# Will this change to a Trainium2 kernel pass its check?

The kernel runs 3 model parts in a row (fnetb, mingru, cerebras) on the 8 cores of one Trainium2 chip. It is written with Tile and Bass and kept as a source tree under src/, which a build step joins into one file. The check builds it, runs it in the instruction-level simulator with the race detector on, and compares the outputs with a reference. The source before the change passes.

## The change

~~~diff
--- a/src/cerebras/keys.py
+++ b/src/cerebras/keys.py
@@ -11,11 +11,9 @@
             i, part = divmod(self.n, 3)
             w, at = c.stream.use(f"key{i}"), 4 + self.n % 4
             bank = ring.take(c, at)
-            for q in (0, 1):
-                for s in (0, 1):
-                    to = bank[:, 256 * q : 256 * q + 256].rearrange("p (f s n) -> p s f n", f=2, s=2)[:, s]
-                    lhsT = w[:, 2 * part + q, 128 * s : 128 * s + 128]
-                    ins = c.PE.matmul(to, lhsT=lhsT, rhs=c.mem["ident"][:].rearrange("p (f n) -> p f n", f=2), start=True, stop=True)
+            for s in range(4):
+                to = bank[:].rearrange("p (f s n) -> p s f n", f=4, s=4)[:, s]
+                ins = c.PE.matmul(to, lhsT=w[:, part, 128 * s : 128 * s + 128], rhs=c.mem["ident"][:].rearrange("p (f n) -> p f n", f=4), start=True, stop=True)
             v = c.pe.by(ins)
             c.holds(c.pe, bank, c.mem["ident"], c.stream.by_name[f"key{i}"].tensor)
             if part == 2:
--- a/src/cerebras/mix.py
+++ b/src/cerebras/mix.py
@@ -10,10 +10,10 @@
     c, mem, out = core, core.mem, core.bank[1]
     wait(c.PE, c.dve, ready)
     waits(c.PE, [t.now for t in c.cached])
-    for q in range(96):
-        for s in (0, 1):
-            lhsT, rhs = mem["values"][:, q, 128 * s : 128 * s + 128], mem["weights_t"][:, s, 2 * q : 2 * q + 2]
-            ins = c.PE.matmul(out[:, 2 * q : 2 * q + 2], lhsT=lhsT, rhs=rhs, start=False, stop=q == 95 and s == 1, skip_group_check=True)
+    for q in range(48):
+        for s in range(4):
+            lhsT, rhs = mem["values"][:, q, 128 * s : 128 * s + 128], mem["weights_t"][:, s, 4 * q : 4 * q + 4]
+            ins = c.PE.matmul(out[:, 4 * q : 4 * q + 4], lhsT=lhsT, rhs=rhs, start=False, stop=q == 47 and s == 3, skip_group_check=True)
     wait(c.DVE, c.pe, c.pe.by(ins))
     v = c.dve.by(c.DVE.tensor_copy(mem["mix_t"][:], out[:, 0:192]))
     c.holds(c.pe, *c.names("new_v", "spread", "values", "weights_t"), out)
--- a/src/cerebras/plan.py
+++ b/src/cerebras/plan.py
@@ -1,27 +1,27 @@
 from src.common.arena import BF, F32
 TENSORS = {
     "v_bias": ("const", 5440, (1, 384), BF), "o_bias": ("const", 6208, (1, 192), BF), "ones32": ("const", 6592, (128, 1), F32),
-    "parity": ("const", 6624, (128, 192), BF),
-    "flipped_keys": ("keys", 0, (128, 192, 128), BF), "values": ("values", 0, (128, 96, 256), BF),
+    "quarter": ("const", 6624, (128, 192), BF),
+    "flipped_keys": ("keys", 0, (128, 192, 128), BF), "values": ("values", 0, (128, 48, 512), BF),
     "row_in": ("act", 16896, (64, 768), BF), "rows_in": ("act", 23040, (64, 768), BF), "stat_in": ("act", 39584, (64, 8), F32),
-    "raw_in": ("act", 39616, (64, 12), F32), "all_mix": ("act", 25728, (128, 8, 192), BF),
+    "raw_in": ("act", 39616, (64, 12), F32), "all_mix": ("act", 26112, (128, 8, 192), BF),
     "all_x": ("act", 18432, (128, 8, 102), F32), "x_sent": ("act", 29600, (128, 102), F32), "h_t": ("act", 3072, (128, 12, 64), BF), "q_t": ("act", 4608, (128, 192), BF),
-    "k_t": ("act", 4992, (128, 192), BF), "qk": ("act", 5376, (128, 192), F32), "new_v": ("act", 24576, (64, 384), BF),
-    "spread": ("act", 25344, (64, 3, 64), BF), "scores": ("act", 0, (128, 192), F32), "weights": ("act", 768, (64, 384), F32),
-    "twice": ("act", 23040, (64, 3, 2, 128), BF), "weights_t": ("act", 37728, (128, 2, 192), BF), "mix_t": ("act", 38496, (128, 192), BF),
-    "x_own": ("act", 28800, (128, 192), F32), "end_bias": ("act", 30368, (1, 192), BF),
+    "k_t": ("act", 4992, (128, 192), BF), "qk": ("act", 5376, (128, 192), F32), "new_v": ("act", 36608, (64, 384), BF),
+    "spread": ("act", 37376, (64, 3, 64), BF), "scores": ("act", 0, (128, 192), F32), "weights": ("act", 768, (64, 384), F32),
+    "fourfold": ("act", 23040, (64, 3, 4, 128), BF), "weights_t": ("act", 34656, (128, 4, 192), BF), "mix_t": ("act", 36192, (128, 192), BF),
+    "x_own": ("act", 37760, (128, 192), F32), "end_bias": ("act", 30368, (1, 192), BF),
     "x_slice": ("act", 30752, (128, 192), BF), "peak": ("act", 31136, (64, 16), F32), "y_own": ("act", 31200, (128, 192), BF),
     "wide_rows": ("act", 31584, (128, 1536), BF), "h2_t": ("act", 0, (128, 12, 128), BF), "hidden3": ("act", 3072, (128, 6, 128), BF),
     **{f"all_hidden{n}": ("act", 6144 + 4096 * n, (128, 8, 256), BF) for n in range(3)}, "all_y": ("act", 0, (128, 8, 192), BF),
 }
-def two_by_two(source):
-    return source.rearrange("b h s e -> (b h s e)").rearrange("(q p x) -> p q x", p=128, x=256)
+def by_fours(source):
+    return source.rearrange("b h s e -> (b h s e)").rearrange("(q p x) -> p q x", p=128, x=512)
 def keys(ins, first, last):
-    source = two_by_two(ins["cerebras_k_past"])
-    return [(f"key{i}", source[:, 6 * i : 6 * i + 6, :], (128, 6, 256), 2) for i in range(first, last)]
+    source = by_fours(ins["cerebras_k_past"])
+    return [(f"key{i}", source[:, 3 * i : 3 * i + 3, :], (128, 3, 512), 2) for i in range(first, last)]
 def values(ins, tensor, first, last, key):
-    source = two_by_two(ins["cerebras_v_past"])
-    return [(f"value{i}", source[:, 6 * i : 6 * i + 6, :], tensor, tensor[:, 6 * i : 6 * i + 6, :], key) for i in range(first, last)]
+    source = by_fours(ins["cerebras_v_past"])
+    return [(f"value{i}", source[:, 3 * i : 3 * i + 3, :], tensor, tensor[:, 3 * i : 3 * i + 3, :], key) for i in range(first, last)]
 def heads(ins):
     fours = lambda name: ins[name].rearrange("(k c p) d -> k p c d", p=128, c=4)
     return [(f"c{n}{k}", fours(f"cerebras_w_{n}")[k], (128, 4, 384), 2) for n in "qkv" for k in range(3)]
--- a/src/cerebras/prepare.py
+++ b/src/cerebras/prepare.py
@@ -2,10 +2,11 @@
 def build(core):
     c, V, mem = core, core.DVE, core.mem
     V.memset(mem["ones32"][:], 1.0)
-    v = c.dve.by(V.memset(mem["parity"][:], 0.0))
+    v = c.dve.by(V.memset(mem["quarter"][:], 0.0))
     wait(V, c.dve, v)
-    on = mem["parity"][:].rearrange("p (q f) -> p q f", f=2)
-    V.memset(on[0:64, :, 0], 1.0)
-    c.dve.by(V.memset(on[64:128, :, 1], 1.0))
-    c.holds(c.dve, *c.names("ones32", "parity"))
+    on = mem["quarter"][:].rearrange("p (q f) -> p q f", f=4)
+    for f in range(4):
+        ins = V.memset(on[32 * f : 32 * f + 32, :, f], 1.0)
+    c.dve.by(ins)
+    c.holds(c.dve, *c.names("ones32", "quarter"))
 
--- a/src/cerebras/weights.py
+++ b/src/cerebras/weights.py
@@ -15,10 +15,10 @@
     r, w = softmax.exponentials(c, c.bank[3][0:64, 0:384], c.bank[2][0:64, 0:3], mem["weights"], peak, ready, SCALE)
     wait(c.DVE, c.dve, r)
     wait(c.ACT, c.dve, r)
-    out, source = mem["twice"], mem["weights"][:].rearrange("p (i s n) -> p i s n", i=3, s=2)
+    out, source = mem["fourfold"], mem["weights"][:].rearrange("p (i s n) -> p i s n", i=3, s=4)
     for i in range(3):
-        to = out[:, i].rearrange("p s (f n) -> p s f n", f=2)
-        inp = source[:, i].unsqueeze(2).broadcast_to([64, 2, 2, 64])
+        to = out[:, i].rearrange("p s (f n) -> p s f n", f=4)
+        inp = source[:, i].unsqueeze(2).broadcast_to([64, 4, 4, 32])
         if i == 2:
             a = c.act.by(c.ACT.activation(to, inp, COPY, scale=peak[:, 6 + i : 7 + i]))
         else:
@@ -34,14 +34,16 @@
     c, mem = core, core.mem
     wait(c.PE, c.dve, d)
     wait(c.PE, c.act, a)
-    for s in (0, 1):
-        for i in range(3):
-            to = c.bank[0][:, 192 * s : 192 * s + 192].rearrange("p (b h) -> p h b", h=3)[:, i]
-            ins = c.PE.matmul(to, lhsT=mem["twice"][:, i, s, :], rhs=mem["ident"][0:64, 0:64], start=True, stop=True)
-    wait(c.DVE, c.pe, c.pe.by(ins))
-    mask = mem["parity"][:].unsqueeze(1).broadcast_to([128, 2, 192])
-    v = c.dve.by(c.DVE.tensor_tensor(mem["weights_t"][:], c.bank[0][:, 0:384].rearrange("p (s f) -> p s f", s=2), mask, op=A.mult))
-    c.holds(c.pe, *c.names("twice", "ident"), c.bank[0])
-    c.holds(c.dve, *c.names("weights_t", "parity"), c.bank[0])
+    mask = mem["quarter"][:].unsqueeze(1).broadcast_to([128, 2, 192])
+    for half, bank in enumerate((c.bank[0], c.bank[3])):
+        for s in (0, 1):
+            for i in range(3):
+                to = bank[:, 192 * s : 192 * s + 192].rearrange("p (b h) -> p h b", h=3)[:, i]
+                ins = c.PE.matmul(to, lhsT=mem["fourfold"][:, i, 2 * half + s, :], rhs=mem["ident"][0:64, 0:64], start=True, stop=True)
+        wait(c.DVE, c.pe, c.pe.by(ins))
+        out = mem["weights_t"][:, 2 * half : 2 * half + 2, :]
+        v = c.dve.by(c.DVE.tensor_tensor(out, bank[:, 0:384].rearrange("p (s f) -> p s f", s=2), mask, op=A.mult))
+    c.holds(c.pe, *c.names("fourfold", "ident"), c.bank[0], c.bank[3])
+    c.holds(c.dve, *c.names("weights_t", "quarter"), c.bank[0], c.bank[3])
     return v
 
~~~

## Review

The diff moves new_v, spread, weights_t, mix_t, x_own and all_mix in the act region of src/cerebras/plan.py, and enlarges fourfold and weights_t. Which other tensors in src/ are placed in the act region, and at which offsets and shapes?

~~~text
$ grep -rnE '"act", ?[0-9]|\("act"|"const", [0-9]' src
src/common/shared.py:3:    "xt0": ("act", 0, (128, 2, 6, 128), BF), "xt1": ("act", 3072, (128, 2, 6, 128), BF), "hidden": ("act", 6144, (128, 12, 256), BF),
src/common/shared.py:4:    "send": ("act", 12288, (128, 768), BF), "rows": ("act", 13824, (128, 768), BF), "keep": ("act", 15360, (128, 768), BF),
src/common/shared.py:5:    **{f"recv{e}": ("act", 16896 + 1536 * e, (128, 768), BF) for e in range(4)},
src/common/shared.py:6:    "stat": ("act", 39424, (128, 8), F32), "raw": ("act", 39456, (128, 12), F32), "spare": ("act", 39520, (128, 8), F32),
src/common/shared.py:7:    "square_sums": ("act", 39552, (128, 2), F32),
src/common/consts.py:5:    "ident32": ("const", 0, (128, 128), F32), "ident": ("const", 512, (128, 128), BF), "ones": ("const", 1984, (1, 128), BF), "hello": ("const", 2240, (128, 16), BF),
src/common/columns.py:5:PLAN = {"cols": ("const", 1024, (128, 112), F32), "vecs": ("const", 1472, (112, 128), BF)}
src/fnetb/plan.py:7:    "wide": ("values", LATER + 9216, (128, 768), F32), "gain_row": ("act", 23040, (1, 768), BF), "bias_row": ("act", 24576, (1, 768), BF),
src/fnetb/plan.py:8:    "down_bias": ("const", 2304, (1, 768), BF),
src/mingru/plan.py:9:    "carry": ("values", LATER + 23264, (128, 2, 6), F32), "step_t": ("act", 35680, (12, 128), F32), "steps_t": ("act", 31584, (12, 8, 128), F32), "opened": ("act", 3072, (128, 2, 256), BF),
src/mingru/plan.py:10:    "forget_bias": ("const", 5376, (128, 12), F32), "out_bias": ("const", 3840, (1, 768), BF),
src/cerebras/plan.py:3:    "v_bias": ("const", 5440, (1, 384), BF), "o_bias": ("const", 6208, (1, 192), BF), "ones32": ("const", 6592, (128, 1), F32),
src/cerebras/plan.py:4:    "parity": ("const", 6624, (128, 192), BF),
src/cerebras/plan.py:6:    "row_in": ("act", 16896, (64, 768), BF), "rows_in": ("act", 23040, (64, 768), BF), "stat_in": ("act", 39584, (64, 8), F32),
src/cerebras/plan.py:7:    "raw_in": ("act", 39616, (64, 12), F32), "all_mix": ("act", 25728, (128, 8, 192), BF),
src/cerebras/plan.py:8:    "all_x": ("act", 18432, (128, 8, 102), F32), "x_sent": ("act", 29600, (128, 102), F32), "h_t": ("act", 3072, (128, 12, 64), BF), "q_t": ("act", 4608, (128, 192), BF),
src/cerebras/plan.py:9:    "k_t": ("act", 4992, (128, 192), BF), "qk": ("act", 5376, (128, 192), F32), "new_v": ("act", 24576, (64, 384), BF),
src/cerebras/plan.py:10:    "spread": ("act", 25344, (64, 3, 64), BF), "scores": ("act", 0, (128, 192), F32), "weights": ("act", 768, (64, 384), F32),
src/cerebras/plan.py:11:    "twice": ("act", 23040, (64, 3, 2, 128), BF), "weights_t": ("act", 37728, (128, 2, 192), BF), "mix_t": ("act", 38496, (128, 192), BF),
src/cerebras/plan.py:12:    "x_own": ("act", 28800, (128, 192), F32), "end_bias": ("act", 30368, (1, 192), BF),
src/cerebras/plan.py:13:    "x_slice": ("act", 30752, (128, 192), BF), "peak": ("act", 31136, (64, 16), F32), "y_own": ("act", 31200, (128, 192), BF),
src/cerebras/plan.py:14:    "wide_rows": ("act", 31584, (128, 1536), BF), "h2_t": ("act", 0, (128, 12, 128), BF), "hidden3": ("act", 3072, (128, 6, 128), BF),
src/cerebras/plan.py:15:    **{f"all_hidden{n}": ("act", 6144 + 4096 * n, (128, 8, 256), BF) for n in range(3)}, "all_y": ("act", 0, (128, 8, 192), BF),
~~~

Among the act placements written in one-line form, steps_t at 31584 and step_t at 35680 of src/mingru/plan.py reach the bytes of the new weights_t at 34656. Hazards: shared act bytes, lost waits on those bytes, doubled staging or PSUM writes, bank 3 reuse, and weight layout. Which lines of src/ name the moved tensors or their new neighbours?

~~~text
$ grep -rnE 'steps?_t\b|x_own|new_v|"spread"|weights_t|mix_t|all_mix|"twice"|parity|row_in|rows_in|x_sent|wide_rows|"spare"' src
src/schedule.py:126:    v = c.links.fan_out(c.links.rows, c.mem["row_in"][:], lambda r: keep[64 * (r % 2) : 64 * (r % 2) + 64, :])
src/schedule.py:129:    c.holds(c.pool, *c.names("keep", "row_in", "x_slice"))
src/common/shared.py:6:    "stat": ("act", 39424, (128, 8), F32), "raw": ("act", 39456, (128, 12), F32), "spare": ("act", 39520, (128, 8), F32),
src/common/exchange.py:18:        self.rows, self.slices = tick("rows_in"), tick("slices_in")
src/common/ready.py:7:    core.dve.by(core.DVE.memset(core.mem["spare"][:], 0.0))
src/common/ready.py:8:    core.holds(core.dve, core.mem["spare"])
src/common/ready.py:10:    c, spare = core, core.mem["spare"]
src/mingru/plan.py:9:    "carry": ("values", LATER + 23264, (128, 2, 6), F32), "step_t": ("act", 35680, (12, 128), F32), "steps_t": ("act", 31584, (12, 8, 128), F32), "opened": ("act", 3072, (128, 2, 256), BF),
src/mingru/carry.py:25:    v = c.dve.by(c.DVE.tensor_copy(mem["step_t"][:], bank[0:12, 0:128]))
src/mingru/carry.py:28:    c.links.gather(c.links.ends, mem["steps_t"][:], mem["step_t"][:])
src/mingru/carry.py:30:    c.holds(c.dve, mem["step_t"])
src/mingru/carry.py:31:    c.holds(c.pool, mem["step_t"])
src/mingru/carry.py:37:        ins = c.PE.transpose(bank[:, 12 * r : 12 * r + 12], mem["steps_t"][:, r, :], mem["ident32"][0:12, 0:12])
src/mingru/carry.py:38:    c.holds(c.pe, mem["steps_t"], mem["ident32"], bank)
src/cerebras/mix.py:8:        c.PE.matmul(to, lhsT=mem["new_v"][:, 128 * i : 128 * i + 128], rhs=mem["spread"][:, i, :], start=i == 0, stop=False, skip_group_check=True)
src/cerebras/mix.py:15:            lhsT, rhs = mem["values"][:, q, 128 * s : 128 * s + 128], mem["weights_t"][:, s, 2 * q : 2 * q + 2]
src/cerebras/mix.py:18:    v = c.dve.by(c.DVE.tensor_copy(mem["mix_t"][:], out[:, 0:192]))
src/cerebras/mix.py:19:    c.holds(c.pe, *c.names("new_v", "spread", "values", "weights_t"), out)
src/cerebras/mix.py:20:    c.holds(c.dve, mem["mix_t"], out)
src/cerebras/mix.py:26:    c.links.gather(c.links.mix, mem["all_mix"][:], mem["mix_t"][:])
src/cerebras/mix.py:27:    c.holds(c.pool, mem["mix_t"], mem["all_mix"])
src/cerebras/intake.py:6:    c, x = core, core.mem["row_in"]
src/cerebras/intake.py:22:            ins = c.PE.matmul(c.bank[h][:, 64 * i : 64 * i + 64], lhsT=mem["rows_in"][:, at : at + 128], rhs=mem["ident"][0:64, 0:64], start=True, stop=True)
src/cerebras/intake.py:31:    c.holds(c.pe, *c.names("rows_in", "ident"), c.bank[0], c.bank[1])
src/cerebras/widen.py:7:    c, mem, x, rows = core, core.mem, core.mem["all_x"], core.mem["wide_rows"]
src/cerebras/widen.py:27:            ins = c.PE.matmul(c.bank[j][:, 128 * i : 128 * i + 128], lhsT=mem["wide_rows"][:, at : at + 128], rhs=mem["ident"][:], start=True, stop=True)
src/cerebras/widen.py:37:    c.holds(c.pe, *c.names("wide_rows", "ident"), *c.bank[0:4])
src/cerebras/plan.py:4:    "parity": ("const", 6624, (128, 192), BF),
src/cerebras/plan.py:6:    "row_in": ("act", 16896, (64, 768), BF), "rows_in": ("act", 23040, (64, 768), BF), "stat_in": ("act", 39584, (64, 8), F32),
src/cerebras/plan.py:7:    "raw_in": ("act", 39616, (64, 12), F32), "all_mix": ("act", 25728, (128, 8, 192), BF),
src/cerebras/plan.py:8:    "all_x": ("act", 18432, (128, 8, 102), F32), "x_sent": ("act", 29600, (128, 102), F32), "h_t": ("act", 3072, (128, 12, 64), BF), "q_t": ("act", 4608, (128, 192), BF),
src/cerebras/plan.py:9:    "k_t": ("act", 4992, (128, 192), BF), "qk": ("act", 5376, (128, 192), F32), "new_v": ("act", 24576, (64, 384), BF),
src/cerebras/plan.py:10:    "spread": ("act", 25344, (64, 3, 64), BF), "scores": ("act", 0, (128, 192), F32), "weights": ("act", 768, (64, 384), F32),
src/cerebras/plan.py:11:    "twice": ("act", 23040, (64, 3, 2, 128), BF), "weights_t": ("act", 37728, (128, 2, 192), BF), "mix_t": ("act", 38496, (128, 192), BF),
src/cerebras/plan.py:12:    "x_own": ("act", 28800, (128, 192), F32), "end_bias": ("act", 30368, (1, 192), BF),
src/cerebras/plan.py:14:    "wide_rows": ("act", 31584, (128, 1536), BF), "h2_t": ("act", 0, (128, 12, 128), BF), "hidden3": ("act", 3072, (128, 6, 128), BF),
src/cerebras/finish.py:7:    v = c.dve.by(c.DVE.tensor_tensor(mem["y_own"][:], c.bank[0][:, 0:192], mem["x_own"][:], op=A.add))
src/cerebras/finish.py:10:    c.holds(c.dve, *c.names("x_own", "y_own"), c.bank[0])
src/cerebras/weights.py:18:    out, source = mem["twice"], mem["weights"][:].rearrange("p (i s n) -> p i s n", i=3, s=2)
src/cerebras/weights.py:28:        s = c.dve.by(c.DVE.tensor_scalar(mem["spread"][:, i, :], mem["ident"][0:64, 0:64], peak[:, 12 + i : 13 + i], None, op0=A.mult))
(56 lines in all)
~~~

The first listing gave offsets but not the rule that guards overlapping bytes. The diff imports from src.common.arena and calls holds. Which lines of src/common define the arena, its placement, holds and names?

~~~text
$ grep -rnE '^ *(def|class) |^from|^import' src/common
src/common/sums.py:1:from src.common.tick import wait
src/common/sums.py:2:def product(core, s, terms):
src/common/sums.py:12:def copy(core, s, out, counts):
src/common/sums.py:21:def send(core, e, counts):
src/common/sums.py:30:def receive(core, e):
src/common/sums.py:38:def share(core, e, xt, ready):
src/common/flip.py:1:from concourse import mybir
src/common/flip.py:2:from src.common.tick import wait
src/common/flip.py:5:def gained(core, act, out, piece, gain, bias):
src/common/flip.py:11:def flip(core, xt, counts, gain, bias=None):
src/common/norm.py:1:from concourse import mybir
src/common/norm.py:2:from src.common.rsqrt import rsqrt
src/common/norm.py:3:from src.common.tick import wait
src/common/norm.py:6:def halves(core):
src/common/norm.py:8:def stats(core, pieces, eps, centred, ready=(), keep=None, of=""):
src/common/norm.py:25:def aggregate(core, raw, eps, centred, of=""):
src/common/norm.py:38:def on_dve(core, out, piece, centred, of=""):
src/common/norm.py:43:def on_act(core, out, piece, centred, of=""):
src/common/norm.py:46:def scale(core, pieces, centred, counted, of=""):
src/common/arena.py:1:from concourse import mybir
src/common/arena.py:5:class Arena:
src/common/arena.py:6:    def __init__(self, nc):
src/common/arena.py:11:    def place(self, name, region, offset, shape, dtype=BF):
src/common/arena.py:21:    def plan(self, table):
src/common/arena.py:24:    def __getitem__(self, name):
src/common/core.py:1:from src.common.arena import Arena
src/common/core.py:2:from src.common.columns import Columns
src/common/core.py:3:from src.common.exchange import Links
src/common/core.py:4:from src.common.stream import Stream
src/common/core.py:5:from src.common.tick import Tick
src/common/core.py:6:class Core:
src/common/core.py:7:    def __init__(self, tc, ins, outs):
src/common/core.py:28:    def section(self, name):
src/common/core.py:30:    def holds(self, tick, *tensors):
src/common/core.py:33:    def names(self, *names):
src/common/core.py:35:class Section:
src/common/core.py:36:    def __init__(self, core, name):
src/common/core.py:38:    def __enter__(self):
src/common/core.py:45:    def __exit__(self, *error):
src/common/stream.py:1:from src.common.arena import REGION
(108 lines in all)
~~~

The greps listed these users: src/mingru/carry.py gathers step_t into steps_t, src/cerebras/mix.py gathers mix_t into all_mix, and src/schedule.py line 126 fans out keep into row_in. The class Arena is in src/common/arena.py. Around src/schedule.py line 126: in which order do mingru and cerebras stages run?

~~~text
$ cat -n src/schedule.py | sed -n '85,164p'
85	    flipped = flip(c, mem["xt1"], scaled, mingru.GAIN)
86	    warm(c, 12)
87	    ready = sums.share(c, 1, mem["xt1"], flipped)
88	    c.links.to_root(0, lambda r: gather[128 * r : 128 * r + 128, :], mem["keep"][:])
89	    c.holds(c.pool, mem["keep"], gather)
90	    c.holds(c.dve, mem["keep"])
91	    c.holds(c.act, mem["keep"])
92	    preload(c, F.Sigmoid)
93	    gates.forget_and_feed(c, mem["xt1"], 0, ready[0])
94	    begun = sides.begin(c, mem["xt1"])
95	    gates.forget_and_feed(c, mem["xt1"], 1, ready[1])
96	    joined = carry.join(c, scan.ends(c))
97	    sided = sides.end(c, mem["xt1"], begun)
98	    carry.exchange(c, joined)
99	    c.stream.pump()
100	    prepared = trail.prepare(c, sided)
101	    c.keys.flip("aaaaaaaaaaaa")
102	    counts = trail.trail(c, carry.combine(c, carry.receive(c)), prepared)
103	    warm(c, 10)
104	    c.stream.pump()
105	    product = lambda s: out.product(c, s, "go", 6, lambda f: (c.dve, counts[s, f]), "out_bias")
106	    sums.send(c, 2, product(1))
107	    product(0)
108	def gated_part(c):
109	    mem = c.mem
110	    c.keys.flip("aaaaaa")
111	    summed = sums.receive(c, 2)
112	    c.stream.pump()
113	    ready = turn_over(c, 2, summed, mingru.EPS, False, mem["xt0"], mingru.MLP_GAIN, keep=mem["keep"], flips="aaaa", idle=12)
114	    counts = gated.up(c, mem["xt0"], ready)
115	    c.stream.pump()
116	    product = lambda s: out.product(c, s, "md", 8, lambda f: (c.dve, counts[f // 2, s]))
117	    sums.send(c, 3, product(1))
118	    product(0)
119	def hand_over(c):
120	    summed = sums.receive(c, 3)
121	    a, d = sums.copy(c, 0, c.mem["keep"], [n for _, n in summed])
122	    wait(c.POOL, c.act, a)
123	    wait(c.POOL, c.dve, d)
124	    keep = c.mem["keep"]
125	    c.stream.pump()
126	    v = c.links.fan_out(c.links.rows, c.mem["row_in"][:], lambda r: keep[64 * (r % 2) : 64 * (r % 2) + 64, :])
127	    c.marks["rows"] = (c.pool, v)
128	    c.sliced = c.links.fan_out(c.links.slices, c.mem["x_slice"][:], lambda r: keep[:, 192 * (r % 4) : 192 * (r % 4) + 192])
129	    c.holds(c.pool, *c.names("keep", "row_in", "x_slice"))
130	    return v
131	def attention(c, arrived, gather):
132	    mem = c.mem
133	    prepare.build(c)
134	    c.links.to_root(1, lambda r: gather[128 * r : 128 * r + 128, :], mem["keep"][:])
135	    c.holds(c.pool, mem["keep"])
136	    c.stream.pump()
137	    while c.keys.n < BANKS:
138	        c.keys.flip("ad"[c.keys.n % 2])
139	        c.stream.pump()
140	    normalized = intake.normalize(c, arrived)
141	    warm(c, 24)
142	    ready = intake.flip(c, normalized)
143	    warm(c, 12)
144	    q, k = heads.query_and_key(c, ready)
145	    v = heads.value(c)
146	    preload(c, F.Exp)
147	    multiplied = scores.multiply(c, q, k)
148	    scored = scores.cached(c, c.keys, q)
149	    new = scores.new(c, multiplied)
150	    c.stream.pump()
151	    d, a, spread = weights.rows(c, scored, new)
152	    mix.new(c, spread, v)
153	    mixed = mix.cached(c, weights.columns(c, d, a))
154	    preload(c, F.Gelu_apprx_tanh)
155	    mix.exchange(c, mixed)
156	def dense_part(c, gathers):
157	    output.exchange(c, output.project(c))
158	    c.holds(c.pool, gathers[1])
159	    c.stream.pump()
160	    warm(c, 90)
161	    dense.up(c, widen.flip(c, widen.normalize(c)))
162	    last.finish(c, dense.down(c))
~~~

The greps named holds at src/common/core.py line 30 and the arena at src/common/arena.py. The hazard of shared act bytes depends on both. What does holds record, how is a section closed, and which stream and exchange objects does the core create?

~~~text
$ cat -n src/common/core.py | sed -n '1,60p'
1	from src.common.arena import Arena
2	from src.common.columns import Columns
3	from src.common.exchange import Links
4	from src.common.stream import Stream
5	from src.common.tick import Tick
6	class Core:
7	    def __init__(self, tc, ins, outs):
8	        self.tc, self.nc, self.ins, self.outs = tc, tc.nc, ins, outs
9	        nc = tc.nc
10	        self.PE, self.ACT, self.DVE, self.POOL, self.SP = nc.tensor, nc.scalar, nc.vector, nc.gpsimd, nc.sync
11	        self.pe, self.act, self.dve, self.pool = (Tick(tc, n) for n in ("pe", "act", "dve", "pool"))
12	        self.first, self.small, self.late = (Tick(tc, n) for n in ("first", "small", "late"))
13	        self.cached = [Tick(tc, f"cached{i}") for i in range(8)]
14	        self.table = [Tick(tc, f"table{i}") for i in range(5)]
15	        self.mem = Arena(nc)
16	        self.bank = self.mem.banks
17	        self.columns = Columns(self)
18	        self.stream = Stream(self)
19	        self.links = Links(self)
20	        self.listed = [self.pe, self.act, self.dve, self.pool, self.first, self.small, self.late, *self.cached]
21	        self.listed += self.table + self.stream.landed
22	        self.together = [self.first, self.small, self.late, *self.table]
23	        self.free = {}
24	        self.marks = {}
25	        self.evacuated = [[] for _ in range(8)]
26	        self.kept = 0
27	        self.held = {}
28	    def section(self, name):
29	        return Section(self, name)
30	    def holds(self, tick, *tensors):
31	        assert tick.n > tick.base, tick.name
32	        self.held.update({(id(t), tick.name): (tick, tick.n, t) for t in tensors})
33	    def names(self, *names):
34	        return [self.mem[n] for n in names]
35	class Section:
36	    def __init__(self, core, name):
37	        self.core, self.name = core, name
38	    def __enter__(self):
39	        c = self.core
40	        for t in c.listed:
41	            t.base, t.seen = t.n, {}
42	        self.done, c.held = {}, {}
43	        self.ctx = c.tc.tile_critical(name=self.name, done=self.done)
44	        return self.ctx.__enter__()
45	    def __exit__(self, *error):
46	        c = self.core
47	        for tick, n, t in c.held.values():
48	            n = tick.n if tick in c.together else n
49	            self.done.setdefault((tick.sem, n - tick.base), []).append(t[:])
50	        for t in c.listed:
51	            if t.n > t.base:
52	                self.done.setdefault((t.sem, t.n - t.base), [])
53	        return self.ctx.__exit__(*error)
~~~

In src/schedule.py carry.exchange at line 98 precedes trail at line 102, and attention builds weights at lines 151 to 153; holds records the last count per tensor and tick. The earlier listing was cut at 40 lines. Which remaining lines of src/cerebras write x_own, new_v, spread and weights_t?

~~~text
$ grep -rnE 'x_own|new_v|spread|weights_t|parity|twice|all_mix|x_slice' src/cerebras
src/cerebras/mix.py:2:def new(core, spread, valued):
src/cerebras/mix.py:4:    wait(c.PE, c.dve, spread)
src/cerebras/mix.py:8:        c.PE.matmul(to, lhsT=mem["new_v"][:, 128 * i : 128 * i + 128], rhs=mem["spread"][:, i, :], start=i == 0, stop=False, skip_group_check=True)
src/cerebras/mix.py:15:            lhsT, rhs = mem["values"][:, q, 128 * s : 128 * s + 128], mem["weights_t"][:, s, 2 * q : 2 * q + 2]
src/cerebras/mix.py:19:    c.holds(c.pe, *c.names("new_v", "spread", "values", "weights_t"), out)
src/cerebras/mix.py:26:    c.links.gather(c.links.mix, mem["all_mix"][:], mem["mix_t"][:])
src/cerebras/mix.py:27:    c.holds(c.pool, mem["mix_t"], mem["all_mix"])
src/cerebras/plan.py:4:    "parity": ("const", 6624, (128, 192), BF),
src/cerebras/plan.py:7:    "raw_in": ("act", 39616, (64, 12), F32), "all_mix": ("act", 25728, (128, 8, 192), BF),
src/cerebras/plan.py:9:    "k_t": ("act", 4992, (128, 192), BF), "qk": ("act", 5376, (128, 192), F32), "new_v": ("act", 24576, (64, 384), BF),
src/cerebras/plan.py:10:    "spread": ("act", 25344, (64, 3, 64), BF), "scores": ("act", 0, (128, 192), F32), "weights": ("act", 768, (64, 384), F32),
src/cerebras/plan.py:11:    "twice": ("act", 23040, (64, 3, 2, 128), BF), "weights_t": ("act", 37728, (128, 2, 192), BF), "mix_t": ("act", 38496, (128, 192), BF),
src/cerebras/plan.py:12:    "x_own": ("act", 28800, (128, 192), F32), "end_bias": ("act", 30368, (1, 192), BF),
src/cerebras/plan.py:13:    "x_slice": ("act", 30752, (128, 192), BF), "peak": ("act", 31136, (64, 16), F32), "y_own": ("act", 31200, (128, 192), BF),
src/cerebras/finish.py:7:    v = c.dve.by(c.DVE.tensor_tensor(mem["y_own"][:], c.bank[0][:, 0:192], mem["x_own"][:], op=A.add))
src/cerebras/finish.py:10:    c.holds(c.dve, *c.names("x_own", "y_own"), c.bank[0])
src/cerebras/weights.py:18:    out, source = mem["twice"], mem["weights"][:].rearrange("p (i s n) -> p i s n", i=3, s=2)
src/cerebras/weights.py:28:        s = c.dve.by(c.DVE.tensor_scalar(mem["spread"][:, i, :], mem["ident"][0:64, 0:64], peak[:, 12 + i : 13 + i], None, op0=A.mult))
src/cerebras/weights.py:31:    c.holds(c.dve, mem["weights"], peak, out, *c.names("spread", "ident"), c.bank[2], c.bank[3])
src/cerebras/weights.py:40:            ins = c.PE.matmul(to, lhsT=mem["twice"][:, i, s, :], rhs=mem["ident"][0:64, 0:64], start=True, stop=True)
src/cerebras/weights.py:42:    mask = mem["parity"][:].unsqueeze(1).broadcast_to([128, 2, 192])
src/cerebras/weights.py:43:    v = c.dve.by(c.DVE.tensor_tensor(mem["weights_t"][:], c.bank[0][:, 0:384].rearrange("p (s f) -> p s f", s=2), mask, op=A.mult))
src/cerebras/weights.py:44:    c.holds(c.pe, *c.names("twice", "ident"), c.bank[0])
src/cerebras/weights.py:45:    c.holds(c.dve, *c.names("weights_t", "parity"), c.bank[0])
src/cerebras/prepare.py:5:    v = c.dve.by(V.memset(mem["parity"][:], 0.0))
src/cerebras/prepare.py:7:    on = mem["parity"][:].rearrange("p (q f) -> p q f", f=2)
src/cerebras/prepare.py:10:    c.holds(c.dve, *c.names("ones32", "parity"))
src/cerebras/heads.py:41:    c.act.by(c.ACT.copy(mem["new_v"][:], out))
src/cerebras/heads.py:43:    c.holds(c.act, mem["new_v"], c.bank[0])
src/cerebras/out.py:7:    c.PE.matmul(out, lhsT=mem["ident"][:], rhs=mem["x_slice"][:], start=True, stop=False)
src/cerebras/out.py:12:        lhsT = mem["all_mix"][:, 2 * g : 2 * g + 2, :].rearrange("p r (b h) -> p h (r b)", h=3)[:, i]
src/cerebras/out.py:16:    c.holds(c.pe, *c.names("ident", "x_slice", "ones", "o_bias", "all_mix"), c.bank[0])
src/cerebras/out.py:24:    c.dve.by(c.DVE.tensor_copy(mem["x_own"][:], out))
src/cerebras/out.py:27:    c.holds(c.dve, x, mem["x_own"], c.bank[0])
~~~

The core lines show that a section's done table lists held tensors per tick. The mingru plan had lines that the offset pattern may have missed, such as computed offsets. Which mingru tensors lie between bytes 34656 and 38528 of act, or in const near 6624?

~~~text
$ cat -n src/mingru/plan.py | sed -n '1,50p'
1	from src.common.arena import BF, F32
2	LATER = 24576
3	TENSORS = {
4	    "state": ("values", LATER, (128, 6, 256), F32), "product": ("values", LATER + 6144, (128, 6, 256), F32),
5	    "decay": ("values", LATER + 12288, (128, 4, 128), F32), "drop": ("values", LATER + 14336, (128, 4, 128), F32),
6	    "feed": ("values", LATER + 16384, (128, 4, 128), F32), "side": ("values", LATER + 18432, (128, 6, 256), BF),
7	    "last": ("values", LATER + 22528, (128, 2, 12), F32),
8	    "step": ("values", LATER + 22624, (128, 12), F32), "carries": ("values", LATER + 23072, (128, 4, 12), F32),
9	    "carry": ("values", LATER + 23264, (128, 2, 6), F32), "step_t": ("act", 35680, (12, 128), F32), "steps_t": ("act", 31584, (12, 8, 128), F32), "opened": ("act", 3072, (128, 2, 256), BF),
10	    "forget_bias": ("const", 5376, (128, 12), F32), "out_bias": ("const", 3840, (1, 768), BF),
11	}
12	def pairs(ins, name):
13	    return ins[name].rearrange("(k c p) d -> k p c d", p=128, c=2)
14	def gates(ins):
15	    w = {n: pairs(ins, f"mingru_w_{n}") for n in "fu"}
16	    return [(f"g{n}{k}", w[n][k], (128, 2, 768), 2) for k in range(3) for n in "fu"]
17	def sides(ins):
18	    return [(f"g{n}{k}", pairs(ins, f"mingru_w_{n}")[k], (128, 2, 768), 2) for n in "yo" for k in range(3)]
19	def up(ins):
20	    w = {n: ins[f"mingru_w_m{m}"].rearrange("(k c p) d -> k p c d", p=128, c=3) for n, m in (("mg", "gate"), ("mu", "up"))}
21	    return [(f"{n}{k}", w[n][k], (128, 3, 1024), 4) for k in range(2) for n in ("mg", "mu")]
22	def down(ins):
23	    return [(f"md{k}", pairs(ins, "mingru_w_mdown")[k], (128, 2, 768), 2) for k in range(4)]
~~~

In src/schedule.py lines 105 to 118 the mingru products call out.product and sums.send. The open question is the buffers behind them. Which tensors does out.product read?

~~~text
$ cat -n src/mingru/out.py | sed -n '1,30p'
1	from src.common import sums
2	def product(core, s, name, chunks, ready, bias=None):
3	    c, mem = core, core.mem
4	    w = [c.stream.use(f"{name}{k}") for k in range(chunks // 2)]
5	    at, terms = slice(128 * s, 128 * s + 128), []
6	    for f in range(chunks):
7	        terms.append((mem["hidden"][:, f, at], lambda h, f=f: w[f // 2][:, f % 2, 384 * h : 384 * h + 384], ready(f)))
8	    if s == 0:
9	        terms.append((mem["ident"][:], lambda h: mem["keep"][:, 384 * h : 384 * h + 384], None))
10	        if bias:
11	            terms.append((mem["ones"][:], lambda h: mem[bias][:, 384 * h : 384 * h + 384], c.late.now))
12	    counts = sums.product(c, s, terms)
13	    c.holds(c.pe, mem["hidden"])
14	    if s == 0:
15	        c.stream.free(*(f"{name}{k}" for k in range(chunks // 2)))
16	        c.holds(c.pe, *c.names("ident", "keep"), *(c.names(bias, "ones") if bias else ()))
17	    return counts
~~~

The grep printed both sides: src/cerebras/out.py line 24 writes x_own on DVE, src/cerebras/heads.py line 41 writes new_v on ACT; src/mingru/plan.py puts only steps_t, step_t and opened in act by literal offset. How does the arena place a tensor, and does it refuse a size or order overlapping bytes?

~~~text
$ cat -n src/common/arena.py | sed -n '1,40p'
1	from concourse import mybir
2	BF, F32 = mybir.dt.bfloat16, mybir.dt.float32
3	REGION = {"const": (0, 7168), "keys": (7168, 49152), "values": (56320, 49152), "ring": (105472, 67584), "act": (173056, 39744)}
4	END = 212800
5	class Arena:
6	    def __init__(self, nc):
7	        self.nc, self.base = nc, -(-nc.sbuf_base // 32) * 32
8	        nc.alloc_sbuf_tensor("arena", [128, END], mybir.dt.uint8)
9	        self.banks = [nc.alloc_psum_tensor(f"bank{i}", [128, 512], F32) for i in range(8)]
10	        self.at = {}
11	    def place(self, name, region, offset, shape, dtype=BF):
12	        start, size = REGION[region]
13	        n = 2 if dtype == BF else 4
14	        for d in shape[1:]:
15	            n *= d
16	        assert offset + n <= size, (name, offset + n, size)
17	        assert offset % 32 == 0, name
18	        t = self.nc.alloc_sbuf_tensor_at(name, list(shape), dtype, offset=self.base + start + offset)
19	        self.at[name] = t
20	        return t
21	    def plan(self, table):
22	        for name, row in table.items():
23	            self.place(name, *row)
24	    def __getitem__(self, name):
25	        return self.at[name]
~~~

From the key and value tuples in the diff: does the stream size slots by the tuple shape?

~~~text
$ cat -n src/common/stream.py | sed -n '1,75p'
1	from src.common.arena import REGION
2	from src.common.tick import Tick, wait, waits
3	UNIT, UNITS, SEMS, DEPTH = 1536, REGION["ring"][1] // 1536, 24, 8
4	RUN = 1024
5	class Load:
6	    def __init__(self, name, source, shape, units, at):
7	        self.name, self.source, self.shape, self.units, self.at = name, source, shape, units, at
8	        self.tensor, self.landed, self.ready, self.freed = None, None, 0, None
9	    def pieces(self):
10	        out, source = self.tensor[:], self.source
11	        if 2 * self.shape[-1] < 2 * RUN:
12	            return [(out, source, None)]
13	        if len(self.shape) == 3:
14	            return [(out[:, i, :], source[:, i, :], RUN) for i in range(self.shape[1])]
15	        return [(out, source, RUN)]
16	class Stream:
17	    def __init__(self, core):
18	        self.core, self.landed = core, [Tick(core.tc, f"load{i}") for i in range(SEMS)]
19	        self.rows, self.loads, self.by_name, self.next, self.head, self.issued = [], [], {}, 0, 0, 0
20	        self.flying = []
21	    def list(self, rows):
22	        for row in rows:
23	            if callable(row) or len(row) != 4:
24	                self.rows.append(row)
25	                continue
26	            name, source, shape, units = row
27	            if self.head % UNITS + units > UNITS:
28	                self.head += UNITS - self.head % UNITS
29	            load = Load(name, source, shape, units, self.head)
30	            self.head += units
31	            self.rows.append(load)
32	            self.loads.append(load)
33	            self.by_name[name] = load
34	    def pump(self):
35	        while self.next < len(self.rows) and self.write(self.rows[self.next]):
36	            self.next += 1
37	    def write(self, row):
38	        c = self.core
39	        if isinstance(row, Load):
40	            return self.ring_load(row)
41	        if callable(row):
42	            row()
43	            return True
44	        if len(row) == 1:
45	            if row[0] in c.marks:
46	                wait(c.SP, *c.marks[row[0]])
47	            return row[0] in c.marks
48	        if row[4] not in c.free:
49	            return False
50	        self.hold()
51	        waits(c.SP, c.free[row[4]])
52	        tick = c.cached[len(self.flying) % len(c.cached)]
53	        self.flying.append((tick, tick.by(c.SP.dma_start(out=row[3], in_=row[1]), 16)))
54	        c.holds(tick, row[2])
55	        return True
56	    def hold(self):
57	        if len(self.flying) >= DEPTH:
58	            wait(self.core.SP, *self.flying[-DEPTH])
59	    def ring_load(self, load):
60	        c, i = self.core, self.issued
61	        over = [x for x in self.loads[:i] if x.at < load.at + load.units - UNITS and x.at + x.units > load.at - UNITS]
62	        if i >= SEMS:
63	            over.append(self.loads[i - SEMS])
64	        if any(x.freed is None for x in over):
65	            return False
66	        self.hold()
67	        load.tensor = c.mem.place(load.name, "ring", load.at % UNITS * UNIT, load.shape)
68	        for x in over:
69	            wait(c.SP, c.pe, x.freed)
70	        load.landed = self.landed[i % SEMS]
71	        for out, source, run in load.pieces():
72	            load.ready = load.landed.by(c.SP.dma_start(out=out, in_=source, max_dma_last_dim=run), 16)
73	        self.flying.append((load.landed, load.ready))
74	        c.holds(load.landed, load.tensor)
75	        self.issued += 1
~~~

The arena asserts size and 32-byte alignment and shares bytes freely; stream slots count 2 units for 3072 bytes either way. Open hazard: weights_t at 34656 to 36192 covers step_t at 35680, read by carry's gather. In the Links class, imported by src/common/core.py, how are gather's local reads awaited?

~~~text
$ cat -n src/common/exchange.py | sed -n '1,80p'
1	from concourse.libnrt import PhysicalAddress
2	from concourse.replica_groups import get_dma_mask_from_physical, logical_to_physical_core_id
3	from src.common.tick import Tick, wait
4	ARMS = 128
5	def route(arm, rank):
6	    there = PhysicalAddress.from_phys(logical_to_physical_core_id(arm.logical - arm.logical % 8 + rank))
7	    return dict(pid=there.pnc, routing_id=there.rid, dma_engine_mask=get_dma_mask_from_physical(arm.pa.phys, there.phys))
8	def engines(to):
9	    return bin(to["dma_engine_mask"]).count("1")
10	class Links:
11	    def __init__(self, core):
12	        tick = lambda name: Tick(core.tc, name, fresh=True)
13	        self.core = core
14	        self.sent, self.lent, self.cast, self.read = (tick(n) for n in ("sent", "lent", "cast", "read"))
15	        self.pair, self.shared = ([tick(f"{n}{e}") for e in range(4)] for n in ("pair", "shared"))
16	        self.ends, self.mix, self.x = (tick(n) for n in ("ends_in", "mix_in", "x_in"))
17	        self.hidden = [tick(f"hidden_in{n}") for n in range(3)]
18	        self.rows, self.slices = tick("rows_in"), tick("slices_in")
19	        self.hello = tick("hello")
20	        self.root = [tick(f"root{i}") for i in range(3)]
21	        self.reads = dict.fromkeys(range(8), 0)
22	    def to_pair(self, arrived, read, theirs, mine):
23	        c = self.core
24	        for arm in c.POOL.switch_core_id(n=ARMS):
25	            c.POOL.remote_dma(theirs, mine, arrived.sem, read.sem, **route(arm, arm.logical % 8 ^ 1))
26	        arrived.arrives(16)
27	        read.arrives(16)
28	        return c.pool.by(c.POOL.nop())
29	    def gather(self, arrived, theirs, mine, settle=True):
30	        c, G = self.core, self.core.POOL
31	        G.remote_dma_broadcast_einops(theirs, mine, arrived.sem, self.cast.sem, repeat="R p f -> S p R f")
32	        self.cast.arrives(G.remote_dma_broadcast_local_sem_inc)
33	        arrived.arrives(16)
34	        if settle:
35	            wait(G, *self.cast.now)
36	        c.pool.by(G.nop())
37	    def arms(self, send, landed):
38	        c, after = self.core, dict(self.reads)
39	        for arm in c.POOL.switch_core_id(n=ARMS):
40	            rank = arm.logical % 8
41	            sent = send(arm, rank)
42	            after[rank] = self.reads[rank] + sent
43	            if sent:
44	                c.POOL.wait_ge(self.read.sem, after[rank])
45	            landed(rank)
46	        self.reads = after
47	        return c.pool.by(c.POOL.nop())
48	    def transfer(self, arm, rank, arrived, theirs, mine):
49	        to = route(arm, rank)
50	        self.core.POOL.remote_dma(theirs, mine, arrived.sem, self.read.sem, **to)
51	        return engines(to)
52	    def fan_out(self, arrived, theirs, mine):
53	        G, transfer = self.core.POOL, self.transfer
54	        send = lambda arm, rank: sum(transfer(arm, r, arrived, theirs, mine(r)) for r in range(8)) if rank == 0 else 0
55	        return self.arms(send, lambda rank: G.wait_ge(arrived.sem, 16 if rank < 4 else 8))
56	    def to_root(self, i, theirs, mine):
57	        G, arrived = self.core.POOL, self.root[i]
58	        send = lambda arm, rank: self.transfer(arm, 0, arrived, theirs(rank), mine)
59	        return self.arms(send, lambda rank: G.wait_ge(arrived.sem, 96) if rank == 0 else None)
60	    def greet(self):
61	        c, t = self.core, self.core.mem["hello"]
62	        v = c.dve.by(c.DVE.memset(t[:, 0:8], 0.0))
63	        wait(c.POOL, c.dve, v)
64	        send = lambda arm, rank: self.transfer(arm, rank ^ 1, self.hello, t[:, 8:16], t[:, 0:8])
65	        self.arms(send, lambda rank: c.POOL.wait_ge(self.hello.sem, 16))
66	        c.holds(c.dve, t)
67	        c.holds(c.pool, t)
~~~

gather waits for its cast count before the POOL nop unless settle is false, and carry.py line 28 passes none, so step_t's local read finishes first. Still open: leftovers of the two-way layout, other users of bank 3, and the order around softmax reads. Which lines of src/cerebras name those, or key slots?

~~~text
$ grep -rnE 'f=2|s=2|two_by_two|bank\[3\]|bank\[2\]|"key|value\{|flipped_keys|exponentials|settle|ring\.|flip\(|wait\(c.(PE|ACT|DVE), c\.(act|dve), (r|a|d|ready)' src/cerebras
src/cerebras/mix.py:11:    wait(c.PE, c.dve, ready)
src/cerebras/intake.py:14:def flip(core, counts):
src/cerebras/widen.py:21:def flip(core, ready):
src/cerebras/plan.py:5:    "flipped_keys": ("keys", 0, (128, 192, 128), BF), "values": ("values", 0, (128, 96, 256), BF),
src/cerebras/plan.py:17:def two_by_two(source):
src/cerebras/plan.py:20:    source = two_by_two(ins["cerebras_k_past"])
src/cerebras/plan.py:21:    return [(f"key{i}", source[:, 6 * i : 6 * i + 6, :], (128, 6, 256), 2) for i in range(first, last)]
src/cerebras/plan.py:23:    source = two_by_two(ins["cerebras_v_past"])
src/cerebras/plan.py:24:    return [(f"value{i}", source[:, 6 * i : 6 * i + 6, :], tensor, tensor[:, 6 * i : 6 * i + 6, :], key) for i in range(first, last)]
src/cerebras/dense.py:11:        bank = ring.take(c, 4 + n)
src/cerebras/dense.py:22:        ring.done(c, 4 + n, c.act)
src/cerebras/dense.py:24:        c.links.gather(c.links.hidden[n], theirs[:], mine, settle=n == 2)
src/cerebras/weights.py:12:        ins = c.PE.transpose(c.bank[3][0:64, 128 * i : 128 * i + 128], lhsT, mem["ident32"][:])
src/cerebras/weights.py:15:    r, w = softmax.exponentials(c, c.bank[3][0:64, 0:384], c.bank[2][0:64, 0:3], mem["weights"], peak, ready, SCALE)
src/cerebras/weights.py:16:    wait(c.DVE, c.dve, r)
src/cerebras/weights.py:17:    wait(c.ACT, c.dve, r)
src/cerebras/weights.py:18:    out, source = mem["twice"], mem["weights"][:].rearrange("p (i s n) -> p i s n", i=3, s=2)
src/cerebras/weights.py:20:        to = out[:, i].rearrange("p s (f n) -> p s f n", f=2)
src/cerebras/weights.py:29:    c.holds(c.pe, *c.names("scores", "ident32"), c.bank[3])
src/cerebras/weights.py:30:    c.holds(c.act, mem["weights"], peak, out, c.bank[3])
src/cerebras/weights.py:31:    c.holds(c.dve, mem["weights"], peak, out, *c.names("spread", "ident"), c.bank[2], c.bank[3])
src/cerebras/weights.py:35:    wait(c.PE, c.dve, d)
src/cerebras/weights.py:36:    wait(c.PE, c.act, a)
src/cerebras/weights.py:43:    v = c.dve.by(c.DVE.tensor_tensor(mem["weights_t"][:], c.bank[0][:, 0:384].rearrange("p (s f) -> p s f", s=2), mask, op=A.mult))
src/cerebras/scores.py:12:        ins = c.PE.matmul(c.bank[1][:, f : f + 1], lhsT=mem["flipped_keys"][:, f, :], rhs=mem["q_t"][:, f : f + 1], start=True, stop=True)
src/cerebras/scores.py:14:    c.holds(c.pe, *c.names("flipped_keys", "q_t"), c.bank[1])
src/cerebras/scores.py:30:        ins = c.PE.matmul(c.bank[2][0:64, i : i + 1], lhsT=lhsT, rhs=mem["ones32"][:], start=True, stop=True)
src/cerebras/scores.py:32:    c.holds(c.pe, *c.names("qk", "ones32"), c.bank[2])
src/cerebras/prepare.py:7:    on = mem["parity"][:].rearrange("p (q f) -> p q f", f=2)
src/cerebras/heads.py:23:        a = c.ACT.activation(of_head(mem["q_t"][:], i), c.bank[2][:, at], IDENTITY, bias=c.columns.col(Q_BIAS, i), scale=1.0)
src/cerebras/heads.py:24:        d = c.DVE.tensor_scalar(of_head(mem["k_t"][:], i), c.bank[3][:, at], c.columns.col(K_BIAS, i), None, op0=A.add)
src/cerebras/heads.py:27:    c.holds(c.pe, mem["h_t"], c.bank[2], c.bank[3])
src/cerebras/heads.py:28:    c.holds(c.act, mem["q_t"], mem["cols"], c.bank[2])
src/cerebras/heads.py:29:    c.holds(c.dve, mem["k_t"], mem["cols"], c.bank[3])
src/cerebras/keys.py:7:    def flip(self, engines):
src/cerebras/keys.py:9:        out = c.mem["flipped_keys"][:]
src/cerebras/keys.py:12:            w, at = c.stream.use(f"key{i}"), 4 + self.n % 4
src/cerebras/keys.py:13:            bank = ring.take(c, at)
src/cerebras/keys.py:16:                    to = bank[:, 256 * q : 256 * q + 256].rearrange("p (f s n) -> p s f n", f=2, s=2)[:, s]
src/cerebras/keys.py:18:                    ins = c.PE.matmul(to, lhsT=lhsT, rhs=c.mem["ident"][:].rearrange("p (f n) -> p f n", f=2), start=True, stop=True)
(44 lines in all)
~~~

The printed lines of the last grep showed no other two-way layout in src/cerebras beyond hunks of the diff; lines 16-17 and 35-36 of weights.py order bank 3 before its reuse. Not read: scores evacuation, the softmax body and the body of tile_critical. The question for the check is whether the relocated bytes and the four-way layout hold.

## Verdict

1. The change alters key and value blocks from 256 to 512 elements, doubles the slices of weights_t, and moves act tensors. Slots stay 3072 bytes per partition.
2. Layout: 512 elements are four rows, and 32 partitions make one head of 128 rows. keys.py stores position 4n+s at s*32+n. weights.py splits by the same (s n), quarter masks partitions 32f to 32f+31, and mix.py uses columns 4q+f. They agree.
3. Bytes: fourfold is 23040 to 26112, all_mix 26112 to 29184, before x_sent at 29600. A remote mix gather therefore misses fourfold. weights_t is 34656 to 36192, after wide_rows ends at 34656; mix_t ends at 36576, new_v is 36608 to 37376, spread ends at 37760, x_own at 38528, below stat at 39424. The arena's 32-byte rule holds.
4. The risk that weighs most: weights_t covers the end of steps_t and all of step_t. Gather waits on cast before its POOL nop (exchange.py 34-36), and carry.py 37-38 reads steps_t on PE long before weights.columns, whose DVE write waits for PE. That risk is likely closed.
5. Bank 3: weights.py 16-17 follows the exponentials, and PE waits on d and a before columns. Each bank is written before a PE count that DVE awaits, and the returned v covers both writes.
6. The softmax body and the scores evacuation stay unread, weighed as low risk.

Forecast: passes.

## The check

~~~text
tile_stack_fnetb_mingru_cerebras.py: 50 modules, 1609 lines
Relative error of output 0 in the simulator: 3.646e-03
Relative error of output 1 in the simulator: 6.246e-03
Relative error of output 2 in the simulator: 7.354e-03
1 passed
~~~

## What the pass rests on

The check passed, with relative errors 3.646e-03, 6.246e-03 and 7.354e-03 for outputs 0, 1 and 2. The change moved all_mix from 25728 to 26112, exactly where fourfold ends. Does mix.exchange order a remote core's write of all_mix after the local reads of fourfold?

~~~text
$ cat -n src/cerebras/mix.py | sed -n '1,30p'
1	from src.common.tick import wait, waits
2	def new(core, spread, valued):
3	    c, mem = core, core.mem
4	    wait(c.PE, c.dve, spread)
5	    wait(c.PE, c.act, valued)
6	    for i in range(3):
7	        to = c.bank[1][:, 0:192].rearrange("p (b h) -> p h b", h=3)[:, i]
8	        c.PE.matmul(to, lhsT=mem["new_v"][:, 128 * i : 128 * i + 128], rhs=mem["spread"][:, i, :], start=i == 0, stop=False, skip_group_check=True)
9	def cached(core, ready):
10	    c, mem, out = core, core.mem, core.bank[1]
11	    wait(c.PE, c.dve, ready)
12	    waits(c.PE, [t.now for t in c.cached])
13	    for q in range(48):
14	        for s in range(4):
15	            lhsT, rhs = mem["values"][:, q, 128 * s : 128 * s + 128], mem["weights_t"][:, s, 4 * q : 4 * q + 4]
16	            ins = c.PE.matmul(out[:, 4 * q : 4 * q + 4], lhsT=lhsT, rhs=rhs, start=False, stop=q == 47 and s == 3, skip_group_check=True)
17	    wait(c.DVE, c.pe, c.pe.by(ins))
18	    v = c.dve.by(c.DVE.tensor_copy(mem["mix_t"][:], out[:, 0:192]))
19	    c.holds(c.pe, *c.names("new_v", "spread", "values", "weights_t"), out)
20	    c.holds(c.dve, mem["mix_t"], out)
21	    return v
22	def exchange(core, mixed):
23	    c, mem = core, core.mem
24	    waits(c.POOL, [c.links.sent.now, c.links.lent.now])
25	    wait(c.POOL, c.dve, mixed)
26	    c.links.gather(c.links.mix, mem["all_mix"][:], mem["mix_t"][:])
27	    c.holds(c.pool, mem["mix_t"], mem["all_mix"])
~~~

The other side is the local reading of fourfold on PE in weights.columns. Which waits stand between the writes of fourfold, the PE reads and the DVE multiplication in the changed file?

~~~text
$ cat -n src/cerebras/weights.py | sed -n '1,50p'
1	from concourse import mybir
2	from src.common import softmax
3	from src.common.tick import wait
4	from src.cerebras.config import SCALE
5	A = mybir.AluOpType
6	COPY = mybir.ActivationFunctionType.Copy
7	def rows(core, scored, new):
8	    c, mem, peak = core, core.mem, core.mem["peak"]
9	    wait(c.PE, c.dve, scored)
10	    for i in range(3):
11	        lhsT = mem["scores"][:].rearrange("p (b h) -> p h b", h=3)[:, i]
12	        ins = c.PE.transpose(c.bank[3][0:64, 128 * i : 128 * i + 128], lhsT, mem["ident32"][:])
13	    v = c.pe.by(ins)
14	    ready = [(c.pe, v), (c.pe, new)]
15	    r, w = softmax.exponentials(c, c.bank[3][0:64, 0:384], c.bank[2][0:64, 0:3], mem["weights"], peak, ready, SCALE)
16	    wait(c.DVE, c.dve, r)
17	    wait(c.ACT, c.dve, r)
18	    out, source = mem["fourfold"], mem["weights"][:].rearrange("p (i s n) -> p i s n", i=3, s=4)
19	    for i in range(3):
20	        to = out[:, i].rearrange("p s (f n) -> p s f n", f=4)
21	        inp = source[:, i].unsqueeze(2).broadcast_to([64, 4, 4, 32])
22	        if i == 2:
23	            a = c.act.by(c.ACT.activation(to, inp, COPY, scale=peak[:, 6 + i : 7 + i]))
24	        else:
25	            d = c.dve.by(c.DVE.tensor_scalar(to, inp, peak[:, 6 + i : 7 + i], None, op0=A.mult))
26	    wait(c.DVE, c.dve, w)
27	    for i in range(3):
28	        s = c.dve.by(c.DVE.tensor_scalar(mem["spread"][:, i, :], mem["ident"][0:64, 0:64], peak[:, 12 + i : 13 + i], None, op0=A.mult))
29	    c.holds(c.pe, *c.names("scores", "ident32"), c.bank[3])
30	    c.holds(c.act, mem["weights"], peak, out, c.bank[3])
31	    c.holds(c.dve, mem["weights"], peak, out, *c.names("spread", "ident"), c.bank[2], c.bank[3])
32	    return d, a, s
33	def columns(core, d, a):
34	    c, mem = core, core.mem
35	    wait(c.PE, c.dve, d)
36	    wait(c.PE, c.act, a)
37	    mask = mem["quarter"][:].unsqueeze(1).broadcast_to([128, 2, 192])
38	    for half, bank in enumerate((c.bank[0], c.bank[3])):
39	        for s in (0, 1):
40	            for i in range(3):
41	                to = bank[:, 192 * s : 192 * s + 192].rearrange("p (b h) -> p h b", h=3)[:, i]
42	                ins = c.PE.matmul(to, lhsT=mem["fourfold"][:, i, 2 * half + s, :], rhs=mem["ident"][0:64, 0:64], start=True, stop=True)
43	        wait(c.DVE, c.pe, c.pe.by(ins))
44	        out = mem["weights_t"][:, 2 * half : 2 * half + 2, :]
45	        v = c.dve.by(c.DVE.tensor_tensor(out, bank[:, 0:384].rearrange("p (s f) -> p s f", s=2), mask, op=A.mult))
46	    c.holds(c.pe, *c.names("fourfold", "ident"), c.bank[0], c.bank[3])
47	    c.holds(c.dve, *c.names("weights_t", "quarter"), c.bank[0], c.bank[3])
48	    return v
~~~

The lines show no wait in mix.exchange on another core's reads: POOL line 24 waits for sent and lent, line 25 for the local mixed count, and weights.py line 42 reads fourfold on PE. Does restoring only the old all_mix offset make the check report a race?

The offset 26112 of all_mix should guard fourfold against remote writes: fourfold ends at byte 23040 + 3*4*128*2 = 26112. With all_mix back at 25728, its first 384 bytes share memory with the last slices of fourfold. The broadcast of a faster core writes all_mix on a slower core, and mix.py lines 24 to 26 wait on local counts that do not show whether the slower core's ACT, DVE and PE have finished with fourfold. The kernel should fail with a data race between the remote write and an access to fourfold.

~~~diff
--- a/src/cerebras/plan.py
+++ b/src/cerebras/plan.py
@@ -4,7 +4,7 @@
     "quarter": ("const", 6624, (128, 192), BF),
     "flipped_keys": ("keys", 0, (128, 192, 128), BF), "values": ("values", 0, (128, 48, 512), BF),
     "row_in": ("act", 16896, (64, 768), BF), "rows_in": ("act", 23040, (64, 768), BF), "stat_in": ("act", 39584, (64, 8), F32),
-    "raw_in": ("act", 39616, (64, 12), F32), "all_mix": ("act", 26112, (128, 8, 192), BF),
+    "raw_in": ("act", 39616, (64, 12), F32), "all_mix": ("act", 25728, (128, 8, 192), BF),
     "all_x": ("act", 18432, (128, 8, 102), F32), "x_sent": ("act", 29600, (128, 102), F32), "h_t": ("act", 3072, (128, 12, 64), BF), "q_t": ("act", 4608, (128, 192), BF),
     "k_t": ("act", 4992, (128, 192), BF), "qk": ("act", 5376, (128, 192), F32), "new_v": ("act", 36608, (64, 384), BF),
     "spread": ("act", 37376, (64, 3, 64), BF), "scores": ("act", 0, (128, 192), F32), "weights": ("act", 768, (64, 384), F32),
~~~

The build should succeed, and the simulator's race detector should stop the run with RaceCondition: a remote write to all_mix against an access to fourfold, likely the PE read or the ACT write of its i = 2 slices.

~~~text
tile_stack_fnetb_mingru_cerebras.py: 50 modules, 1609 lines
E   concourse.bass_interp.WorkerRaceCondition: Worker process crashed during simulation: 2 (exit code 1), 3 (exit code 1), 4 (exit code 1), 5 (exit code 1), 6 (exit code 1), 7 (exit code 1), 8 (exit code 1)
E   Worker 2 raised bass_rust.RaceCondition: Multi-core race on timed_kernel/all_mix_151: prior op issued by core 1, current op issued by core 0 (detected on core 1)
E   WRITE(timed_kernel/all_mix_151) without proper synchronization with prior op READ(timed_kernel/fourfold_162) which is core 1 PE instruction #1459, but this WRITE is only synchronized with core 1 PE instructions through #1062.
E   Prior Instruction I-6705 :  PE Matmult out=[dt.float32@bank3_set+2:[[512, 128], [3, 64]]] in=[dt.bfloat16@timed_kernel/ident_95_set:[[128, 64], [1, 64]], dt.bfloat16@timed_kernel/fourfold_162_set+1280:[[1536, 64], [1, 128]]] start_tensor_calc=True stop_tensor_calc=True tile_size=(64, 128) tile_position=(0, 0)  layer=timed_kernel
E   Current Instruction I-6918 :  PL RemoteDMABroadcastHostgenTriggerAnt wait:S[dve]>=169 out=[dt.bfloat16@timed_kernel/all_mix_151_set:[[1536, 128], [1, 1536]]] in=[dt.bfloat16@timed_kernel/mix_t_164_set:[[192, 128], [1, 192]]] contiguous_bytes=384 remote_sem=158 remote_sem_name=mix_in local_sem_update=SyncUpdate(sync_type='semaphore', id=147, ant_name='cast', update_mode='sem-add-imm', update_value=16, update_reg=None) src_stride_d=0 src_stride_i=262144 src_stride_j=0 dst_stride_s=384 dst_stride_i=262144 dst_stride_j=0 dim_i=128 dim_j=1 dst_shared=False cce=0 cce_dtype=0 replica_group_size=8 port_peer_only=False  layer=timed_kernel
E   Prior READ AP: PhysicalAccessPattern(ap=[[1536, 64], [1, 128]], offset=1280, dtype=dt.bfloat16, dynamic_ap_info=None, memref='timed_kernel/fourfold_162', memsetref='timed_kernel/fourfold_162_set', shape_register=None, bass_ap=None)
E   Current WRITE AP: PhysicalAccessPattern(ap=[[1536, 128], [1, 192]], offset=0, dtype=dt.bfloat16, dynamic_ap_info=None, memref='timed_kernel/all_mix_151', memsetref='timed_kernel/all_mix_151_set', shape_register=None, bass_ap=None)
E   Shadow view of prior READ:1690
E   Shadow view of current WRITE:2076
E   Prior Instruction Traceback:
E     File "test_sim_stack_fnetb_mingru_cerebras.py", line 1161, in test_tile_stack_fnetb_mingru_cerebras
E       _rtest()
E     File "test_sim_stack_fnetb_mingru_cerebras.py", line 867, in test_tile_stack_fnetb_mingru_cerebras
E       _ret = tile_stack_fnetb_mingru_cerebras_kernel(tc, ins, outs)
E     File "src/main.py:17, in tile_stack_fnetb_mingru_cerebras_kernel
E       schedule__run(tc, ins, outs)
E     File "src/schedule.py:24, in schedule__run
E       schedule__attention(c, schedule__hand_over(c), gathers[1])
E     File "src/schedule.py:153, in schedule__attention
E       mixed = cerebras_mix__cached(c, cerebras_weights__columns(c, d, a))
E     File "src/cerebras/weights.py:42, in cerebras_weights__columns
E       ins = c.PE.matmul(to, lhsT=mem["fourfold"][:, i, 2 * half + s, :], rhs=mem["ident"][0:64, 0:64], start=True, stop=True)
E   Current Instruction Traceback:
E     File "test_sim_stack_fnetb_mingru_cerebras.py", line 1161, in test_tile_stack_fnetb_mingru_cerebras
E       _rtest()
E     File "test_sim_stack_fnetb_mingru_cerebras.py", line 867, in test_tile_stack_fnetb_mingru_cerebras
E       _ret = tile_stack_fnetb_mingru_cerebras_kernel(tc, ins, outs)
E     File "src/main.py:17, in tile_stack_fnetb_mingru_cerebras_kernel
E       schedule__run(tc, ins, outs)
E     File "src/schedule.py:24, in schedule__run
E       schedule__attention(c, schedule__hand_over(c), gathers[1])
E     File "src/schedule.py:155, in schedule__attention
E       cerebras_mix__exchange(c, mixed)
E     File "src/cerebras/mix.py:26, in cerebras_mix__exchange
E       c.links.gather(c.links.mix, mem["all_mix"][:], mem["mix_t"][:])
E     File "src/common/exchange.py:31, in gather
E       G.remote_dma_broadcast_einops(theirs, mine, arrived.sem, self.cast.sem, repeat="R p f -> S p R f")
E     File "concourse/bass.py", line 830, in remote_dma_broadcast_einops
E   (The other workers' errors are in this exception's `raised`, and on stderr.)
1 failed
~~~

## Why

In src/cerebras/plan.py the changed all_mix starts at byte 26112 of act, where fourfold ends (23040 + 3072). The gather in src/cerebras/mix.py line 26 writes all_mix on other cores. Before it, POOL waits for sent, lent and its own core's DVE count. With the offset alone set back to 25728, the run failed with WorkerRaceCondition: core 0's broadcast into all_mix on core 1 was not synchronized with a PE read of fourfold there (src/cerebras/weights.py line 42). The changed kernel passed with 26112. These runs do not isolate the other moved tensors, the four-way layout or the second use of bank 3. In these runs, the gather into all_mix raced when its bytes overlapped fourfold and held when they did not; in the source before the change, twice and all_mix are disjoint too.

Read before the verdict: src/schedule.py:85-164, src/common/core.py:1-60, src/mingru/plan.py:1-50, src/mingru/out.py:1-30, src/common/arena.py:1-40, src/common/stream.py:1-75, src/common/exchange.py:1-80.
